# Will this change to a Trainium2 kernel pass its check?

The kernel runs 3 model parts in a row (mamba780, stable3, mt5d) on the 8 cores of one Trainium2 chip. It is written with Tile and Bass and kept as a source tree under src/, which a build step joins into one file. The check builds it, runs it in the instruction-level simulator with the race detector on, and compares the outputs with a reference. The source before the change passes.

## The change

~~~diff
--- a/src/common/consts.py
+++ b/src/common/consts.py
@@ -2,6 +2,7 @@
 from src.common.types import ALU, BF, F32, P
 EPS = (1e-5, 1e-6)
 class Consts:
+    LN_EXP = "natural_log_exp_and_others"
     def __init__(self, core):
         nc, keep = core.nc, core.arena.region("keep")
         self.keep = keep
--- a/src/common/exchange.py
+++ b/src/common/exchange.py
@@ -1,16 +1,16 @@
 from src.common.types import CORES
 GROUP = [list(range(CORES))]
 class Gather:
-    def __init__(self, core, *pairs, patterns=None):
+    def __init__(self, core, *pairs, stream=None):
         self.pairs = pairs
         outs = [dst for dst, _, _ in pairs]
-        with core.tc.collective(replica_groups=GROUP, shared_outs=outs, sems=len(pairs)) as cc:
+        with core.tc.collective(replica_groups=GROUP, shared_outs=outs, sems=len(pairs), stream=stream) as cc:
             incs = [
                 cc.remote_dma_broadcast_einops(dst, src, remote_sem=sem, repeat=pattern or "R p f -> S p R f")
                 for (dst, src, pattern), sem in zip(pairs, cc.sems)
             ]
             for (dst, _, _), sem, inc in zip(pairs, cc.sems, incs):
                 cc.wait_inc(sem, inc, acquire=[dst])
-def gather(core, dst, src, pattern=None):
-    Gather(core, (dst, src, pattern))
+def gather(core, dst, src, pattern=None, stream=None):
+    Gather(core, (dst, src, pattern), stream=stream)
 
--- a/src/common/stream.py
+++ b/src/common/stream.py
@@ -1,5 +1,5 @@
 from concourse import bass
-LONGEST = 2048
+LONGEST = 1536
 def rows_by_partition(src, blocks):
     return src.rearrange("(p j) c -> p j c", j=blocks)
 def rows_by_block(src, width):
--- a/src/main.py
+++ b/src/main.py
@@ -29,7 +29,7 @@
 def tile_stack_mamba780_stable3_mt5d_kernel(tc, ins, outs):
     nc = tc.nc
     with tc.sbuf_pool(name="arena", bufs=1) as sbuf, tc.psum_pool(name="banks", bufs=1) as psum:
-        core = Core(tc, ins, outs, Arena(sbuf, psum), pid=nc.partition_id())
+        core = Core(tc, ins, outs, Arena(sbuf, psum))
         core.consts = Consts(core)
         with tc.manual_schedule():
             schedule.run(core)
--- a/src/mamba780/layer.py
+++ b/src/mamba780/layer.py
@@ -3,6 +3,7 @@
 from src.mamba780 import conv, decay, inproj, mix, outproj
 def front(core, w):
     nc = core.nc
+    nc.scalar.preload_act_table_set(core.consts.LN_EXP)
     xg = inproj.transposed_input(core, w)
     r, spread = inproj.row_scale(core, w)
     dt, step = decay.time_steps(core, w, xg, r)
@@ -21,5 +22,7 @@
     nc.scalar.activation(gate[:], gate[:], ACT.Silu)
     link = mix.masked_link(core, w, u2)
     values = mix.weighted_values(core, w, u2, dt)
-    return mix.mix(core, w, u2, fade, link, values, gate, cols)
+    send = mix.mix(core, w, u2, fade, link, values, gate, cols)
+    nc.scalar.preload_act_table_set(core.consts.LN_EXP)
+    return send
 
--- a/src/mamba780/outproj.py
+++ b/src/mamba780/outproj.py
@@ -21,6 +21,6 @@
     nc.vector.scalar_tensor_tensor(y[:], ps[:], r[:], w.x_cols[:], op0=ALU.mult, op1=ALU.add)
     y0 = core.consts.keep.tile([P, CORES, c.COLS], BF, name="y0")
     gather(core, y0[:], y[:])
-    nc.scalar.dma_start(out=core.outs[0][:, :], in_=y0[:].rearrange("p r f -> p (r f)"))
+    nc.gpsimd.dma_start(out=core.outs[0][:, :], in_=y0[:].rearrange("p r f -> p (r f)"))
     return y0
 
--- a/src/mamba780/plan.py
+++ b/src/mamba780/plan.py
@@ -9,6 +9,12 @@
         self.acts = acts
         self.x = acts.tile([P, c.D], BF, name="m_x")
         stream.load(core, self.x[:], ins["mamba780_x"][:, :])
+        w_u = ins["mamba780_w_u"]
+        self.w_u = mw.tile([P, c.KD, c.VAL], BF, name="m_wu")
+        self.w_pg = mw.tile([P, c.KD, c.PG], BF, name="m_wpg")
+        self.w_z = mw.tile([P, c.KD, c.VAL], BF, name="m_wz")
+        stream.load(core, self.w_pg[:], stream.rows_by_partition(w_u[:, c.INNER : c.INNER + c.PG], c.KD))
+        core.pid = nc.partition_id()
         self.g_a = acts.tile([P, c.KD], BF, name="m_ga")
         stream.small(core, self.g_a[:], ins["mamba780_g_a"].rearrange("(p j) -> p j", j=c.KD))
         self.w_dt = mw.tile([P, c.KD, c.HEADS], BF, name="m_wdt")
@@ -28,12 +34,7 @@
         stream.small(core, self.rows[c.UB * c.TAPS :, :], ins["mamba780_g_o"].rearrange("(m p) -> m p", p=P))
         self.x_cols = acts.tile([P, c.COLS], BF, name="m_xcols")
         stream.small(core, self.x_cols[:], stream.columns(ins["mamba780_x"], core, 0, c.COLS, c.COLS), "gpsimd")
-        self.w_u = mw.tile([P, c.KD, c.VAL], BF, name="m_wu")
-        self.w_pg = mw.tile([P, c.KD, c.PG], BF, name="m_wpg")
-        self.w_z = mw.tile([P, c.KD, c.VAL], BF, name="m_wz")
-        w_u = ins["mamba780_w_u"]
         stream.load(core, self.w_u[:], stream.rows_by_partition(stream.columns(w_u, core, 0, c.VAL, c.VAL), c.KD))
-        stream.load(core, self.w_pg[:], stream.rows_by_partition(w_u[:, c.INNER : c.INNER + c.PG], c.KD))
         stream.load(core, self.w_z[:], stream.rows_by_partition(ins["mamba780_w_z"][:, :], c.KD))
         self.w_o = mw.tile([P, CORES * c.VB, c.COLS], BF, name="m_wo")
         stream.load(core, self.w_o[:], stream.rows_by_block(ins["mamba780_w_o"][:, :], P))
--- a/src/mt5d/layer.py
+++ b/src/mt5d/layer.py
@@ -1,10 +1,7 @@
 from src.common.exchange import Gather
 from src.common.types import BF, CORES, F32, P
-from src.mt5d import attention, mlp, norm, output, selfattn
+from src.mt5d import attention, mlp, norm, output
 from src.mt5d import config as c
-def self_half(core, w, x2, mask, q):
-    h, x = norm.first(core, w, x2)
-    return selfattn.run(core, w, h, x, mask, q)
 def cross_half(core, w, x, keys, values, q):
     h = norm.columns(core, w, x, 1, 1, "t_hc")
     attention.place_queries(core, q, attention.project_queries(core, h, w.w["cq"], 0, "t_cq"))
--- a/src/mt5d/memory.py
+++ b/src/mt5d/memory.py
@@ -23,6 +23,6 @@
     t = w.mem_side.tile
     every_k = t([P, CORES, c.KD * c.MINE_MEM], BF, name="t_ck")
     every_v = t([c.MINE_MEM, CORES, c.D], BF, name="t_cv")
-    Gather(core, (every_k[:], keys[:].rearrange("p m n -> p (m n)"), None), (every_v[:], values[:], None))
+    Gather(core, (every_k[:], keys[:].rearrange("p m n -> p (m n)"), None), (every_v[:], values[:], None), stream="side")
     return every_k, every_v
 
--- a/src/mt5d/selfattn.py
+++ b/src/mt5d/selfattn.py
@@ -25,9 +25,8 @@
     every = t([c.T, 3, CORES, c.COLS], BF, name="t_qkv")
     gather(core, every[:], own[:], "R p n f -> S p n R f")
     return every[:].rearrange("p n r f -> p n (r f)")
-def run(core, w, h, x, mask, q):
+def run(core, w, rows, x, mask, q):
     nc, t = core.nc, w.acts.tile
-    rows = project(core, w, h)
     banks = [core.arena.bank(5 + i, [P, c.KD, c.T], BF, name=f"t_qktps{i}") for i in range(2)]
     for i in range(2):
         for m in range(c.KD):
--- a/src/schedule.py
+++ b/src/schedule.py
@@ -4,48 +4,61 @@
 from src.mt5d import attention as mt5_attention
 from src.mt5d import layer as mt5
 from src.mt5d import memory as mt5_memory
+from src.mt5d import norm as mt5_norm
 from src.mt5d import plan as mt5_plan
 from src.mt5d import selfattn as mt5_self
 from src.stable3 import keys as stable_keys
 from src.stable3 import norm, oproj, qkv, scores, softmax, tables, values
 from src.stable3 import plan as stable_plan
+CHUNK = 5
 def run(core):
     m = mamba_plan.Weights(core)
     s = stable_plan.Weights(core)
     kt = stable_keys.Transposer(core)
     send = mamba.front(core, m)
     every = mamba_out.exchange(core, m, send)
-    kt.pump(6)
     tab = tables.Tables(core, s)
     y0 = mamba_out.project_out(core, m, every)
-    kt.pump(8)
+    kt.pump(CHUNK)
     cached = stable_plan.Values(core)
     x = oproj.doubled(core, s, y0)
     xn = norm.normalized(core, s, y0)
-    kt.pump(3)
     h = norm.transposed(core, s, xn)
     turned = qkv.queries(core, s, tab, h)
     spread = scores.spread_queries(core, s, tab, turned)
+    kt.pump(CHUNK)
     k = qkv.turn_rows(core, s, qkv.project(core, s, h, "k", 5))
     v = qkv.project(core, s, h, "v", 6)
+    out = stable_plan.Output(core)
     own = qkv.own_scores(core, s, turned, k)
-    out = stable_plan.Output(core)
-    kt.pump(stable_keys.UNITS)
-    sc = scores.cache_scores(core, s, kt, spread)
+    sc = scores.CacheScores(core, s, kt, spread)
+    sc.chunk()
+    sc.chunk()
+    for _ in range(4):
+        kt.pump(CHUNK)
+        sc.chunk()
     t = mt5_plan.Weights(core)
+    p, new = softmax.weights(core, s, sc.out, own)
     t.load_qkv()
-    p, new = softmax.weights(core, s, sc, own)
-    mixed = values.mix(core, s, tab, cached, p, new, v)
+    mix = values.Mix(core, s, tab, p, new, v)
+    for i in range(values.CHUNKS):
+        mix.chunk(i, cached)
+        if i:
+            mix.fold(i - 1)
+    mix.fold(values.CHUNKS - 1)
     t.load_memory()
-    x2 = oproj.run(core, s, out, mixed, x)
     for n in ("o", "cq", "co"):
         t.load_square(n)
     t.load_mlp()
+    x2 = oproj.near(core, s, out, mix.out, x)
     mask = mt5_self.causal(core, t)
     q_self, q_cross = (mt5_attention.blank_queries(core, t, n) for n in ("t_qself", "t_qcross"))
+    h, x0 = mt5_norm.first(core, t, x2)
+    rows = mt5_self.project(core, t, h)
+    oproj.far(core, s, out, x, x2)
     keys, vals = mt5_memory.project(core, t)
     keys, vals = mt5_memory.exchange(core, t, keys, vals)
-    xs = mt5.self_half(core, t, x2, mask, q_self)
+    xs = mt5_self.run(core, t, rows, x0, mask, q_self)
     xc = mt5.cross_half(core, t, xs, keys, vals, q_cross)
     mt5.mlp_half(core, t, xc)
 
--- a/src/stable3/oproj.py
+++ b/src/stable3/oproj.py
@@ -7,8 +7,8 @@
     flat = y0[:].rearrange("p r f -> p (r f)")
     width = flat.shape[1]
     x = w.small.tile([c.B, c.D], BF, name="s_x")
-    core.nc.scalar.dma_start(out=x[:, :width], in_=flat[c.FIRST :, :])
-    core.nc.scalar.dma_start(out=x[:, width:], in_=flat[c.FIRST :, : c.D - width])
+    core.nc.gpsimd.dma_start(out=x[:, :width], in_=flat[c.FIRST :, :])
+    core.nc.gpsimd.dma_start(out=x[:, width:], in_=flat[c.FIRST :, : c.D - width])
     return x
 def project(core, w, every, weight, x, first, width, bank, name):
     ps = core.arena.bank(bank, [c.B, width], name=f"s_{name}ps")
@@ -17,16 +17,17 @@
     y = w.late.tile([c.B, width], BF, name=f"s_y{name}")
     core.nc.vector.tensor_tensor(y[:], ps[:], x[:, bass.ds(core.pid * width + first, width)], op=ALU.add)
     return y
-def run(core, w, out, mixed, x):
-    every = w.late.tile([c.E, CORES, c.HEADS * c.B], BF, name="s_every")
+def near(core, w, out, mixed, x):
+    every = w.every = w.late.tile([c.E, CORES, c.HEADS * c.B], BF, name="s_every")
     gather(core, every[:], mixed[:].rearrange("e n b -> e (n b)"))
-    near = project(core, w, every, out.near, x, 0, c.NEAR, 5, "near")
+    own = project(core, w, every, out.near, x, 0, c.NEAR, 5, "near")
     x2 = core.consts.keep.tile([c.B, CORES, c.NEAR], BF, name="x2")
-    gather(core, x2[:], near[:])
-    far = project(core, w, every, out.far, x, c.X2, c.FAR, 6, "far")
+    gather(core, x2[:], own[:])
+    return x2
+def far(core, w, out, x, x2):
+    own = project(core, w, w.every, out.far, x, c.X2, c.FAR, 6, "far")
     rest = w.late.tile([c.B, CORES, c.FAR], BF, name="s_rest")
-    gather(core, rest[:], far[:])
-    core.nc.scalar.dma_start(out=core.outs[1][:, : c.X2], in_=x2[:].rearrange("p r f -> p (r f)"))
-    core.nc.scalar.dma_start(out=core.outs[1][:, c.X2 :], in_=rest[:].rearrange("p r f -> p (r f)"))
-    return x2
+    gather(core, rest[:], own[:], stream="side")
+    core.nc.sync.dma_start(out=core.outs[1][:, : c.X2], in_=x2[:].rearrange("p r f -> p (r f)"))
+    core.nc.sync.dma_start(out=core.outs[1][:, c.X2 :], in_=rest[:].rearrange("p r f -> p (r f)"))
 
--- a/src/stable3/scores.py
+++ b/src/stable3/scores.py
@@ -1,7 +1,8 @@
 from src.common.matmul import BankGroup
-from src.common.types import ACT, ALU, BF, P
+from src.common.types import ACT, ALU, BF, F32, P
 from src.stable3 import config as c
 PAIRS_A_BANK = 16
+PAIRS_A_CHUNK = 8
 def spread_queries(core, w, tables, turned):
     nc = core.nc
     out = w.small.tile([P, len(c.PARTS), c.PAIRS, c.HEADS], BF, name="s_qspread")
@@ -16,24 +17,33 @@
             else:
                 nc.vector.tensor_scalar(out[:, part, :, :], src, mask, None, op0=ALU.mult)
     return out
-def cache_scores(core, w, kt, queries):
-    nc = core.nc
-    out = w.small.tile([P, c.B * c.SLO], name="s_s", dtype=core.consts.ident32[:].dtype)
-    ps = core.arena.bank(5, [P, c.PAIRS, c.COMBOS, c.HEADS], name="s_sps")
-    for bank in range(c.PAIRS // PAIRS_A_BANK):
-        add = BankGroup(nc, PAIRS_A_BANK * c.BLOCKS)
-        for pair in range(bank * PAIRS_A_BANK, (bank + 1) * PAIRS_A_BANK):
+class CacheScores:
+    def __init__(self, core, w, kt, queries):
+        self.core, self.kt, self.queries = core, kt, queries
+        self.out = w.small.tile([P, c.B * c.SLO], F32, name="s_s")
+        self.chunks = 0
+    def chunk(self):
+        pairs = range(self.chunks * PAIRS_A_CHUNK, (self.chunks + 1) * PAIRS_A_CHUNK)
+        bank = pairs[0] // PAIRS_A_BANK
+        if pairs[0] % PAIRS_A_BANK == 0:
+            self.ps = self.core.arena.bank(5 + bank, [P, PAIRS_A_BANK, c.COMBOS, c.HEADS], name=f"s_sps{bank}")
+            self.add = BankGroup(self.core.nc, PAIRS_A_BANK * c.BLOCKS)
+        for pair in pairs:
             for k in range(c.BLOCKS):
                 combos = c.combos(k)
-                add(
-                    ps[:, pair, combos[0] : combos[-1] + 1, :],
-                    kt.block(pair, k),
-                    queries[:, c.FIRST_PART[k] : c.FIRST_PART[k + 1], pair, :],
+                self.add(
+                    self.ps[:, pair % PAIRS_A_BANK, combos[0] : combos[-1] + 1, :],
+                    self.kt.block(pair, k),
+                    self.queries[:, c.FIRST_PART[k] : c.FIRST_PART[k + 1], pair, :],
                 )
-    flat = ps[:].rearrange("p a c n -> p (a c) n")
-    for n in range(c.HEADS):
-        rows = slice(n * c.SHI, (n + 1) * c.SHI)
-        engine = nc.vector.tensor_copy if n % 2 else nc.scalar.copy
-        engine(out[rows, :], flat[rows, :, n])
-    return out
+        self.chunks += 1
+        if pairs[-1] % PAIRS_A_BANK == PAIRS_A_BANK - 1:
+            self._own_heads(bank)
+    def _own_heads(self, bank):
+        nc = self.core.nc
+        flat = self.ps[:].rearrange("p a c n -> p (a c) n")
+        cols = slice(bank * PAIRS_A_BANK * c.COMBOS, (bank + 1) * PAIRS_A_BANK * c.COMBOS)
+        for n in range(c.HEADS):
+            rows = slice(n * c.SHI, (n + 1) * c.SHI)
+            (nc.vector.tensor_copy if n % 2 else nc.scalar.copy)(self.out[rows, cols], flat[rows, :, n])
 
--- a/src/stable3/values.py
+++ b/src/stable3/values.py
@@ -1,45 +1,54 @@
 from src.common.matmul import BankGroup
 from src.common.types import ALU, BF, F32, P
 from src.stable3 import config as c
-PAIRS_A_BANK = 8
-def mix(core, w, tables, values, p, new, v):
-    nc, t, parts = core.nc, w.late.tile, len(c.PARTS)
-    diag = t([c.B, c.HEADS, c.B], BF, name="s_pdiag")
-    for n in range(c.HEADS):
-        nc.vector.tensor_scalar(diag[:, n, :], core.consts.ident[: c.B, : c.B], new[:, n : n + 1], None, op0=ALU.mult)
-    total = core.arena.bank(1, [c.E, c.B, c.HEADS], name="s_lps")
-    add = BankGroup(nc, c.SLO + c.HEADS)
-    by_slo = p[:].rearrange("p (b s) n -> p s b n", s=c.SLO)
-    for s in range(c.SLO):
-        add(total[:], core.consts.ones[:, : c.E], by_slo[:, s, :, :])
-    for n in range(c.HEADS):
-        add(total[:, :, n], core.consts.ones[: c.B, : c.E], diag[:, n, :])
-    folded = core.arena.over("s_qspread", [P, c.PAIRS, parts, c.HEADS], BF, name="s_pv")
-    by_pair = p[:].rearrange("p (a c) n -> p a c n", c=c.COMBOS)
-    for group in range(c.PAIRS // PAIRS_A_BANK):
-        ps = core.arena.bank(2 + group % 3, [P, PAIRS_A_BANK, parts, c.HEADS], name=f"s_pvps{group}")
-        add = BankGroup(nc, PAIRS_A_BANK * c.BLOCKS)
-        pairs = range(group * PAIRS_A_BANK, (group + 1) * PAIRS_A_BANK)
-        for i, pair in enumerate(pairs):
+PAIRS_A_CHUNK = 8
+CHUNKS = c.PAIRS // PAIRS_A_CHUNK
+class Mix:
+    def __init__(self, core, w, tables, p, new, v):
+        nc, t, parts = core.nc, w.late.tile, len(c.PARTS)
+        self.core, self.tables, self.w = core, tables, w
+        self.by_pair = p[:].rearrange("p (a c) n -> p a c n", c=c.COMBOS)
+        diag = t([c.B, c.HEADS, c.B], BF, name="s_pdiag")
+        for n in range(c.HEADS):
+            nc.vector.tensor_scalar(diag[:, n, :], core.consts.ident[: c.B, : c.B], new[:, n : n + 1], None, op0=ALU.mult)
+        total = core.arena.bank(1, [c.E, c.B, c.HEADS], name="s_lps")
+        add = BankGroup(nc, c.SLO + c.HEADS)
+        by_slo = p[:].rearrange("p (b s) n -> p s b n", s=c.SLO)
+        for s in range(c.SLO):
+            add(total[:], core.consts.ones[:, : c.E], by_slo[:, s, :, :])
+        for n in range(c.HEADS):
+            add(total[:, :, n], core.consts.ones[: c.B, : c.E], diag[:, n, :])
+        self.inverse = t([c.E, c.B, c.HEADS], F32, name="s_linv")
+        nc.vector.reciprocal(self.inverse[:], total[:])
+        self.folded = core.arena.over("s_qspread", [P, c.PAIRS, parts, c.HEADS], BF, name="s_pv")
+        self.sums = core.arena.bank(0, [c.E, c.PAIRS, 2, c.HEADS], name="s_ops")
+        self.add = BankGroup(nc, c.HEADS + CHUNKS * parts)
+        by_b = self.sums[:].rearrange("e a b n -> e (a b) n")
+        for n in range(c.HEADS):
+            self.add(by_b[:, :, n], v[:, n, :], diag[:, n, :])
+        self.out = t([c.E, c.HEADS, c.B], BF, name="s_mix")
+    def chunk(self, i, values):
+        core, nc, parts = self.core, self.core.nc, len(c.PARTS)
+        ps = core.arena.bank(2 + i % 3, [P, PAIRS_A_CHUNK, parts, c.HEADS], name=f"s_pvps{i}")
+        add = BankGroup(nc, PAIRS_A_CHUNK * c.BLOCKS)
+        first = i * PAIRS_A_CHUNK
+        pairs = slice(first, first + PAIRS_A_CHUNK)
+        for j in range(PAIRS_A_CHUNK):
             for k in range(c.BLOCKS):
                 combos = c.combos(k)
                 add(
-                    ps[:, i, c.FIRST_PART[k] : c.FIRST_PART[k + 1], :],
-                    values.block(pair, k),
-                    by_pair[:, pair, combos[0] : combos[-1] + 1, :],
+                    ps[:, j, c.FIRST_PART[k] : c.FIRST_PART[k + 1], :],
+                    values.block(first + j, k),
+                    self.by_pair[:, first + j, combos[0] : combos[-1] + 1, :],
                 )
-        mask = tables.holds[:].unsqueeze(1).unsqueeze(3).to_broadcast([P, PAIRS_A_BANK, parts, c.HEADS])
-        nc.vector.tensor_tensor(folded[:, pairs[0] : pairs[-1] + 1, :, :], ps[:], mask, op=ALU.mult)
-    sums = core.arena.bank(0, [c.E, c.PAIRS, 2, c.HEADS], name="s_ops")
-    add = BankGroup(nc, parts + c.HEADS)
-    for part, (k, combo) in enumerate(c.PARTS):
-        add(sums[:, :, combo // c.SLO, :], tables.fold[:, k, :], folded[:, :, part, :])
-    by_b = sums[:].rearrange("e a b n -> e (a b) n")
-    for n in range(c.HEADS):
-        add(by_b[:, :, n], v[:, n, :], diag[:, n, :])
-    inverse = t([c.E, c.B, c.HEADS], F32, name="s_linv")
-    nc.vector.reciprocal(inverse[:], total[:])
-    out = t([c.E, c.HEADS, c.B], BF, name="s_mix")
-    nc.vector.tensor_tensor(out[:].rearrange("e n b -> e b n"), by_b, inverse[:], op=ALU.mult)
-    return out
+        mask = self.tables.holds[:].unsqueeze(1).unsqueeze(3).to_broadcast([P, PAIRS_A_CHUNK, parts, c.HEADS])
+        nc.vector.tensor_tensor(self.folded[:, pairs, :, :], ps[:], mask, op=ALU.mult)
+    def fold(self, i):
+        nc, first = self.core.nc, i * PAIRS_A_CHUNK
+        pairs, bs = slice(first, first + PAIRS_A_CHUNK), slice(2 * first, 2 * (first + PAIRS_A_CHUNK))
+        for part, (k, combo) in enumerate(c.PARTS):
+            self.add(self.sums[:, pairs, combo // c.SLO, :], self.tables.fold[:, k, :], self.folded[:, pairs, part, :])
+        by_b = self.sums[:].rearrange("e a b n -> e (a b) n")
+        dst = self.out[:].rearrange("e n b -> e b n")[:, bs, :]
+        nc.vector.tensor_tensor(dst, by_b[:, bs, :], self.inverse[:, bs, :], op=ALU.mult)
 
~~~

## Review

The diff keeps `core.arena.over("s_qspread", ...)` in `src/stable3/values.py` and splits the score tile requested from PSUM bank 5 in `src/stable3/scores.py` into tiles at bank `5 + bank`. From those names, this look asks where in `src/` regions, overlays and banks are requested.

~~~text
$ grep -rnE 'region\(|\.over\(|\.bank\(|def (bank|over|region|tile)|free\(|release' src
src/main.py:29:def tile_stack_mamba780_stable3_mt5d_kernel(tc, ins, outs):
src/stable3/norm.py:28:        ps = core.arena.bank(bank, [P, blocks, P], BF, name=f"s_xt{bank}")
src/stable3/values.py:10:    total = core.arena.bank(1, [c.E, c.B, c.HEADS], name="s_lps")
src/stable3/values.py:17:    folded = core.arena.over("s_qspread", [P, c.PAIRS, parts, c.HEADS], BF, name="s_pv")
src/stable3/values.py:20:        ps = core.arena.bank(2 + group % 3, [P, PAIRS_A_BANK, parts, c.HEADS], name=f"s_pvps{group}")
src/stable3/values.py:33:    sums = core.arena.bank(0, [c.E, c.PAIRS, 2, c.HEADS], name="s_ops")
src/stable3/tables.py:23:        ps = core.arena.bank(7, [P, c.BLOCKS, c.E], BF, name="s_foldps")
src/stable3/plan.py:8:        region = core.arena.region("wqkv")
src/stable3/plan.py:9:        small = self.small = core.arena.region("l2")
src/stable3/plan.py:10:        self.late = core.arena.region("l2b")
src/stable3/plan.py:37:        self.core, self.at = core, core.arena.region("kt").at
src/stable3/plan.py:47:        region = core.arena.region("vc")
src/stable3/plan.py:51:                region = core.arena.region("vlast")
src/stable3/plan.py:61:        region = core.arena.region("so")
src/stable3/scores.py:9:        ps = core.arena.bank(2 + k % 3, [P, c.PAIRS, 2, c.HEADS], name=f"s_qsps{k}")
src/stable3/scores.py:22:    ps = core.arena.bank(5, [P, c.PAIRS, c.COMBOS, c.HEADS], name="s_sps")
src/stable3/softmax.py:8:    ps = core.arena.bank(2, [c.B, c.HEADS, c.SHI], name="s_maxps")
src/stable3/softmax.py:21:    ps = core.arena.bank(3, [P, c.B], name="s_maxrow")
src/stable3/qkv.py:7:    ps = core.arena.bank(4, [c.E, c.HEADS, c.B], name="s_qps")
src/stable3/qkv.py:12:    ps = core.arena.bank(7, [c.E, c.B, c.HEADS], name="s_qtps")
src/stable3/qkv.py:18:    ps = core.arena.bank(bank, [c.B, c.HEADS, c.E], name=f"s_{name}ps")
src/stable3/qkv.py:35:    ps = core.arena.bank(4, [c.B, c.HEADS, c.E], BF, name="s_qrowps")
src/stable3/oproj.py:14:    ps = core.arena.bank(bank, [c.B, width], name=f"s_{name}ps")
src/stable3/keys.py:23:            ps = self.core.arena.bank(self.done % 2, [P, PER_BANK, P], BF, name=f"s_ktps{self.done}")
src/mamba780/mix.py:7:    ps = core.arena.bank(6, [P, c.T], name="m_linkps")
src/mamba780/mix.py:14:    ps = core.arena.bank(2, [P, c.VB, P], BF, name="m_valps")
src/mamba780/mix.py:31:    ps = core.arena.bank(3, [P, c.VB, c.T], name="m_mixps")
src/mamba780/mix.py:42:    total = core.arena.bank(6, [P, 1], name="m_sqps")
src/mamba780/inproj.py:10:        ps = a.bank(bank, [P, count, c.T], BF, name=f"m_xt{bank}")
src/mamba780/inproj.py:23:    ps = a.bank(6, [P, c.T], F32, name="m_rps")
src/mamba780/inproj.py:30:    ps = core.arena.bank(6, [P, rows + rows % 2], BF, name="m_rowps")
src/mamba780/inproj.py:36:    ps = core.arena.bank(bank, [P, blocks, c.T], F32, name=name)
src/mamba780/decay.py:8:    ps = core.arena.bank(6, [P, c.HEADS], F32, name="m_dtps")
src/mamba780/decay.py:20:    ps = a.bank(6, [P, c.HEADS], F32, name="m_runps")
src/mamba780/decay.py:26:        ps = a.bank(bank, [P, len(heads), c.T], F32, name=f"m_runb{bank}")
src/mamba780/plan.py:8:        mw, acts = core.arena.region("mw"), core.arena.region("l1")
src/mamba780/conv.py:18:        ps = a.bank(bank, [P, len(blocks), c.T], name=f"m_conv{bank}")
src/mamba780/outproj.py:15:    ps = core.arena.bank(4, [P, c.COLS], name="m_yps")
src/common/arena.py:28:    def tile(self, shape, dtype=BF, name=None):
src/common/arena.py:37:    def region(self, name):
(64 lines in all)
~~~

The printed lines include requests such as `src/stable3/values.py:33` (`s_ops` on bank 0) and `src/stable3/keys.py:23` (banks 0 and 1); which regions share bytes is not shown. `region` and `tile` are at `src/common/arena.py:28-37`. How does that file place the regions, and what bytes do `l2`, `l2b`, `kt`, `l1`, `mw` and `so` cover?

~~~text
$ cat -n src/common/arena.py | sed -n '1,80p'
1	from src.common.types import BF, BYTES, F32
2	BANK = 2048
3	SBUF_PLAN = {
4	    "kt": (0, 71_680),
5	    "vc": (71_680, 51_200),
6	    "vlast": (61_440, 10_240),
7	    "l1": (71_680, 51_200),
8	    "wqkv": (122_880, 38_400),
9	    "so": (122_880, 20_480),
10	    "l2b": (143_360, 17_920),
11	    "mw": (161_280, 33_952),
12	    "l2": (161_280, 33_952),
13	    "keep": (195_232, 17_248),
14	    "tw": (0, 61_440),
15	    "tm": (71_680, 51_200),
16	    "l3": (161_280, 33_952),
17	}
18	def size_of(shape, dtype):
19	    need = BYTES[dtype]
20	    for n in shape[1:]:
21	        need *= n
22	    return -(-need // 32) * 32
23	class Region:
24	    def __init__(self, arena, name):
25	        self.arena, self.name = arena, name
26	        self.at, self.size = SBUF_PLAN[name]
27	        self.end = self.at + self.size
28	    def tile(self, shape, dtype=BF, name=None):
29	        need = size_of(shape, dtype)
30	        assert self.at + need <= self.end, f"region {self.name} is full at {name}: {need} > {self.end - self.at}"
31	        offset, self.at = self.at, self.at + need
32	        return self.arena.place(offset, shape, dtype, name)
33	class Arena:
34	    def __init__(self, sbuf, psum):
35	        self.sbuf, self.psum = sbuf, psum
36	        self.places = {}
37	    def region(self, name):
38	        return Region(self, name)
39	    def place(self, offset, shape, dtype, name):
40	        self.places[name] = (offset, size_of(shape, dtype))
41	        return self.sbuf.tile(list(shape), dtype, offset=offset, name=name)
42	    def over(self, old, shape, dtype=BF, name=None):
43	        at, size = self.places[old]
44	        assert size_of(shape, dtype) <= size, f"{name} does not fit over {old}"
45	        return self.place(at, shape, dtype, name)
46	    def bank(self, first, shape, dtype=F32, name=None):
47	        return self.psum.tile(list(shape), dtype, offset=first * BANK, name=name)
~~~

`src/common/arena.py:3-17` gives every range: `l2`, `mw` and `l3` all start at 161280, `tw` lies in `kt`, `tm` equals `l1` and `vc`, and `vlast` lies in the end of `kt`. The diff moves `oproj.far`, which reads `s_x`, behind `mt5_norm.first`. Which tiles does `src/stable3/plan.py` place in `l2`, `l2b`, `so`, `kt` and `vlast`, at what sizes?

~~~text
$ cat -n src/stable3/plan.py | sed -n '1,75p'
1	from src.common import stream
2	from src.common.types import BF, P
3	from src.stable3 import config as c
4	CHUNK = 16
5	class Weights:
6	    def __init__(self, core):
7	        ins, nc = core.ins, core.nc
8	        region = core.arena.region("wqkv")
9	        small = self.small = core.arena.region("l2")
10	        self.late = core.arena.region("l2b")
11	        self.w = {}
12	        for n in ("q", "k", "v"):
13	            w = self.w[n] = region.tile([P, c.KD, c.COLS], BF, name="s_w" + n)
14	            for first, blocks in c.GROUPS:
15	                rows = ins["stable3_w_" + n][first * P : (first + blocks) * P, :]
16	                stream.load(core, w[:, first : first + blocks, :], stream.rows_by_partition(rows, blocks))
17	        self.gains = small.tile([P, 2, c.KD], BF, name="s_gains")
18	        for i, n in enumerate(("g_a", "b_a")):
19	            for first, blocks in c.GROUPS:
20	                src = ins["stable3_" + n][first * P : (first + blocks) * P].rearrange("(p j) -> p j", j=blocks)
21	                stream.small(core, self.gains[:, i, first : first + blocks], src, "gpsimd")
22	        self.turn = small.tile([c.E, 3], BF, name="s_turn")
23	        nc.gpsimd.memset(self.turn[:, 0:1], 1.0)
24	        nc.gpsimd.memset(self.turn[:, 1:], 0.0)
25	        cos, sin = (ins["stable3_" + n].rearrange("o e -> e o") for n in ("cos", "sin"))
26	        h = c.HALF
27	        for rows, col, src in ((0, 0, cos), (h, 0, cos), (h, 1, sin), (0, 2, sin)):
28	            stream.small(core, self.turn[rows : rows + h, col : col + 1], src, "gpsimd")
29	        self.angles = small.tile([c.B, 2, c.HALF], BF, name="s_angles")
30	        for i, n in enumerate(("cos", "sin")):
31	            stream.small(core, self.angles[:, i, :], ins["stable3_" + n][0, :].partition_broadcast(c.B), "gpsimd")
32	def cache_view(cache, first, count):
33	    return cache[first : first + count].rearrange("b h (p s) e -> (h p) b (s e)", s=c.SLO)
34	SLOT = CHUNK * c.SLO * c.E * 2
35	class Keys:
36	    def __init__(self, core):
37	        self.core, self.at = core, core.arena.region("kt").at
38	        self.raw = []
39	        for i in range(c.B // CHUNK):
40	            t = core.arena.place(self.at + (i + 1) * SLOT, [P, CHUNK, c.SLO * c.E], BF, f"s_kin{i}")
41	            stream.load(core, t[:], cache_view(core.ins["stable3_k_past"], i * CHUNK, CHUNK))
42	            self.raw.append(t)
43	    def transposed_chunk(self, i):
44	        return self.core.arena.place(self.at + i * SLOT, [P, CHUNK // 2 * c.BLOCKS, P], BF, f"s_kt{i}")
45	class Values:
46	    def __init__(self, core):
47	        region = core.arena.region("vc")
48	        self.chunks = []
49	        for i in range(c.B // CHUNK):
50	            if i == c.B // CHUNK - 1:
51	                region = core.arena.region("vlast")
52	            t = region.tile([P, CHUNK, c.SLO * c.E], BF, name=f"s_v{i}")
53	            stream.load(core, t[:], cache_view(core.ins["stable3_v_past"], i * CHUNK, CHUNK))
54	            self.chunks.append(t)
55	    def block(self, pair, k):
56	        first = pair * 2 % CHUNK
57	        t = self.chunks[pair * 2 // CHUNK]
58	        return t[:, first : first + 2, :].rearrange("p b f -> p (b f)")[:, k * P : (k + 1) * P]
59	class Output:
60	    def __init__(self, core):
61	        region = core.arena.region("so")
62	        w_o = core.ins["stable3_w_o"]
63	        self.near = region.tile([c.E, c.D // c.E, c.NEAR], BF, name="s_wnear")
64	        self.far = region.tile([c.E, c.D // c.E, c.FAR], BF, name="s_wfar")
65	        for t, first, width in ((self.near, 0, c.NEAR), (self.far, c.X2, c.FAR)):
66	            src = stream.columns(w_o, core, first, width, width).rearrange("(h e) c -> e h c", e=c.E)
67	            stream.load(core, t[:], src)
~~~

`src/stable3/plan.py:9-31` shows `l2` starting with `s_gains`, `s_turn` and `s_angles`; `s_x` follows later through `w.small`. Lines 45-54 put the last value tile over the last key tile. For the `s_x` hazard: which region does `w.acts` of `mt5d` use, and what does `mt5_plan.Weights` place in it and in `tw` and `tm`?

~~~text
$ cat -n src/mt5d/plan.py | sed -n '1,60p'
1	from src.common import stream
2	from src.common.types import BF, CORES, P
3	from src.mt5d import config as c
4	class Weights:
5	    def __init__(self, core):
6	        self.core, ins = core, core.ins
7	        self.region, self.mem_side = core.arena.region("tw"), core.arena.region("tm")
8	        self.acts = core.arena.region("l3")
9	        self.w = {}
10	        self.gains = core.consts.keep.tile([P, 3, c.KD], BF, name="t_gains")
11	        for i, n in enumerate(("g_a", "g_c", "g_m")):
12	            stream.small(core, self.gains[:, i, :], ins["mt5d_" + n].rearrange("(p j) -> p j", j=c.KD), "gpsimd")
13	    def load_qkv(self):
14	        w = self.w["qkv"] = self.region.tile([P, 3, c.KD, c.COLS], BF, name="t_wqkv")
15	        for i, n in enumerate("qkv"):
16	            stream.load(self.core, w[:, i, :, :], stream.rows_by_partition(self.core.ins["mt5d_w_" + n][:, :], c.KD))
17	    def load_memory(self):
18	        self.mem = self.mem_side.tile([c.MINE_MEM, c.D], BF, name="t_mem")
19	        stream.load(self.core, self.mem[:], self.core.ins["mt5d_mem"][:, :])
20	        for n in ("ck", "cv"):
21	            self._square(n, True)
22	    def load_square(self, n):
23	        self._square(n, n == "cq")
24	    def load_mlp(self):
25	        core = self.core
26	        for n in ("gate", "up"):
27	            w = self.w[n] = self.region.tile([P, c.KD, c.HID], BF, name="t_w" + n)
28	            stream.load(core, w[:], stream.rows_by_partition(core.ins["mt5d_w_" + n][:, :], c.KD))
29	        w = self.w["down"] = self.region.tile([P, CORES * c.HB, c.COLS], BF, name="t_wdown")
30	        stream.load(core, w[:], stream.rows_by_block(core.ins["mt5d_w_down"][:, :], P))
31	    def _square(self, n, by_partition):
32	        w = self.w[n] = self.region.tile([P, c.KD, c.D], BF, name="t_w" + n)
33	        src = self.core.ins["mt5d_w_" + n][:, :]
34	        view = stream.rows_by_partition(src, c.KD) if by_partition else stream.rows_by_block(src, P)
35	        stream.load(self.core, w[:], view)
~~~

The diff calls `mt5_norm.first` and `mt5_self.project` ahead of `oproj.far`, which still reads `s_x` in `l2`; whether that is safe is not yet shown. Which tiles does `src/mt5d/norm.py` allocate in `first`, in which region, order and size, and which of them would lie at the bytes where `l2` lies?

~~~text
$ cat -n src/mt5d/norm.py | sed -n '1,60p'
1	from concourse import bass
2	from src.common import norms
3	from src.common.transpose import transpose_blocks
4	from src.common.types import ALU, BF, F32, P
5	from src.mt5d import config as c
6	def first(core, w, x2):
7	    nc, t = core.nc, w.acts.tile
8	    flat = x2[:].rearrange("p r f -> p (r f)")
9	    total, r = t([c.T, 1], F32, name="t_ss"), t([c.T, 1], F32, name="t_r")
10	    junk = t([c.T, c.D], BF, name="t_junk")
11	    norms.square_sum(core, total[:], flat, junk[:])
12	    norms.inv_root(core, r[:], total[:], c.D, c.EPS)
13	    xn = t([c.T, c.D], BF, name="t_xn")
14	    nc.vector.tensor_scalar(xn[:], flat, r[:], None, op0=ALU.mult)
15	    mine = bass.ds(core.pid * c.MINE, c.MINE)
16	    raw = core.arena.bank(2, [P, c.KD, c.T], BF, name="t_xtps")
17	    transpose_blocks(core, raw, flat, range(c.KD), stride=c.KD)
18	    x = t([P, c.KD, c.MINE], F32, name="t_x0")
19	    nc.vector.tensor_copy(x[:], raw[:, :, mine])
20	    scaled = core.arena.bank(3, [P, c.KD, c.T], BF, name="t_xnps")
21	    transpose_blocks(core, scaled, xn, range(c.KD), stride=c.KD)
22	    h = t([P, c.KD, c.T], BF, name="t_h")
23	    nc.vector.tensor_tensor(h[:], scaled[:], gain(w, 0, c.T), op=ALU.mult)
24	    return h, x
25	def gain(w, i, n):
26	    return w.gains[:, i, :].unsqueeze(2).to_broadcast([P, c.KD, n])
27	def columns(core, w, x, i, bank, name):
28	    nc, t = core.nc, w.acts.tile
29	    squares = t([P, c.KD, c.MINE], F32, name=name + "sq")
30	    nc.vector.tensor_tensor(squares[:], x[:], x[:], op=ALU.mult)
31	    ps = core.arena.bank(bank, [P, c.MINE], name=name + "ps")
32	    for j in range(c.KD):
33	        nc.tensor.matmul(ps[:], lhsT=core.consts.ones32[:], rhs=squares[:, j, :], start=j == 0, stop=j == c.KD - 1)
34	    r = t([P, c.MINE], F32, name=name + "r")
35	    norms.inv_root(core, r[:], ps[:], c.D, c.EPS)
36	    scaled = t([P, c.KD, c.MINE], F32, name=name + "xr")
37	    nc.vector.tensor_tensor(scaled[:], x[:], r[:].unsqueeze(1).to_broadcast([P, c.KD, c.MINE]), op=ALU.mult)
38	    h = t([P, c.KD, c.MINE], BF, name=name)
39	    nc.vector.tensor_tensor(h[:], scaled[:], gain(w, i, c.MINE), op=ALU.mult)
40	    return h
~~~

`mt5d` uses `l3` at 161280 for `w.acts`. `norm.first` places `t_ss`, `t_r`, `t_junk`, `t_xn`, `t_x0` and `t_h` there, so `l3` tiles now precede the read of `s_x` in `oproj.far`. For the bytes of `s_x`, this grep of `src/stable3` asks for the `small` tiles and for the constants that size them.

~~~text
$ grep -rnE 'small\.tile|= w\.small|small$|^[A-Z][A-Za-z_0-9, ]* = |over\(' src/stable3
src/stable3/norm.py:5:PIECE = 512
src/stable3/norm.py:7:    nc, t = core.nc, w.small.tile
src/stable3/norm.py:24:    gains = w.small.tile([P, 2, c.KD], F32, name="s_gains32")
src/stable3/norm.py:26:    h = w.small.tile([P, c.KD, c.B], BF, name="s_h")
src/stable3/config.py:2:B = 96
src/stable3/config.py:3:FIRST = P - B
src/stable3/config.py:4:D = 2560
src/stable3/config.py:5:HEADS = 32 // CORES
src/stable3/config.py:6:E = 80
src/stable3/config.py:7:COLS = HEADS * E
src/stable3/config.py:8:GROUPS = ((0, 8), (8, 4), (12, 8))
src/stable3/config.py:9:KD = 20
src/stable3/config.py:10:HALF = 10
src/stable3/config.py:11:SLO = 4
src/stable3/config.py:12:SHI = 32
src/stable3/config.py:13:PAIRS = B // 2
src/stable3/config.py:14:BLOCKS = 5
src/stable3/config.py:15:COMBOS = 8
src/stable3/config.py:16:SCALE = 0.111803399
src/stable3/config.py:17:EPS = 1e-6
src/stable3/config.py:18:NEAR = 96
src/stable3/config.py:19:FAR = 224
src/stable3/config.py:20:X2 = CORES * NEAR
src/stable3/config.py:23:PARTS = [(k, combo) for k in range(BLOCKS) for combo in combos(k)]
src/stable3/config.py:24:FIRST_PART = [sum(len(combos(j)) for j in range(k)) for k in range(BLOCKS + 1)]
src/stable3/values.py:4:PAIRS_A_BANK = 8
src/stable3/values.py:17:    folded = core.arena.over("s_qspread", [P, c.PAIRS, parts, c.HEADS], BF, name="s_pv")
src/stable3/tables.py:7:        self.w, small = w, w.small
src/stable3/tables.py:8:        grid = small.tile([P, c.BLOCKS, c.COMBOS], F32, name="s_grid")
src/stable3/tables.py:16:        self.holds = small.tile([P, len(c.PARTS)], F32, name="s_holds")
src/stable3/tables.py:20:        self.spread = small.tile([c.E, c.COMBOS, c.E], BF, name="s_spread")
src/stable3/tables.py:22:        self.fold = small.tile([P, c.BLOCKS, c.E], BF, name="s_fold")
src/stable3/tables.py:32:        shifts = small.tile([c.E, 2, c.E], F32, name="s_shifts")
src/stable3/tables.py:38:        out32 = small.tile([c.E, c.E], F32, name="s_turn32")
src/stable3/tables.py:42:        out = small.tile([c.E, c.E], BF, name="s_turnm")
src/stable3/plan.py:4:CHUNK = 16
src/stable3/plan.py:17:        self.gains = small.tile([P, 2, c.KD], BF, name="s_gains")
src/stable3/plan.py:22:        self.turn = small.tile([c.E, 3], BF, name="s_turn")
src/stable3/plan.py:29:        self.angles = small.tile([c.B, 2, c.HALF], BF, name="s_angles")
src/stable3/plan.py:34:SLOT = CHUNK * c.SLO * c.E * 2
(53 lines in all)
~~~

The `l3` side needs the same: `src/mt5d/plan.py:8` makes it `w.acts`, and `src/mt5d/norm.py:6-22` allocates from it. Which constants and which `w.acts` tiles does `src/mt5d` hold, so that the bytes of `causal`, `blank_queries`, `norm.first` and `project` can be set against `s_x`?

~~~text
$ grep -rnE 'acts\.tile|[^a-z_]t\(\[|^[A-Z][A-Za-z_0-9, ]* = |mem_side|^def ' src/mt5d
src/mt5d/selfattn.py:8:def causal(core, w):
src/mt5d/selfattn.py:9:    nc, t = core.nc, w.acts.tile
src/mt5d/selfattn.py:10:    later = t([c.T, c.T], BF, name="t_later")
src/mt5d/selfattn.py:15:    pick = t([c.T, c.ROWS // c.MINE, c.MINE], BF, name="t_pick")
src/mt5d/selfattn.py:19:def project(core, w, h):
src/mt5d/selfattn.py:20:    nc, t = core.nc, w.acts.tile
src/mt5d/selfattn.py:23:    own = t([c.T, 3, c.COLS], BF, name="t_qkvown")
src/mt5d/selfattn.py:25:    every = t([c.T, 3, CORES, c.COLS], BF, name="t_qkv")
src/mt5d/selfattn.py:28:def run(core, w, h, x, mask, q):
src/mt5d/selfattn.py:29:    nc, t = core.nc, w.acts.tile
src/mt5d/selfattn.py:36:    keys = t([P, c.KD, c.T], BF, name="t_k")
src/mt5d/norm.py:6:def first(core, w, x2):
src/mt5d/norm.py:7:    nc, t = core.nc, w.acts.tile
src/mt5d/norm.py:9:    total, r = t([c.T, 1], F32, name="t_ss"), t([c.T, 1], F32, name="t_r")
src/mt5d/norm.py:10:    junk = t([c.T, c.D], BF, name="t_junk")
src/mt5d/norm.py:13:    xn = t([c.T, c.D], BF, name="t_xn")
src/mt5d/norm.py:18:    x = t([P, c.KD, c.MINE], F32, name="t_x0")
src/mt5d/norm.py:22:    h = t([P, c.KD, c.T], BF, name="t_h")
src/mt5d/norm.py:25:def gain(w, i, n):
src/mt5d/norm.py:27:def columns(core, w, x, i, bank, name):
src/mt5d/norm.py:28:    nc, t = core.nc, w.acts.tile
src/mt5d/norm.py:29:    squares = t([P, c.KD, c.MINE], F32, name=name + "sq")
src/mt5d/norm.py:34:    r = t([P, c.MINE], F32, name=name + "r")
src/mt5d/norm.py:36:    scaled = t([P, c.KD, c.MINE], F32, name=name + "xr")
src/mt5d/norm.py:38:    h = t([P, c.KD, c.MINE], BF, name=name)
src/mt5d/config.py:2:T = 96
src/mt5d/config.py:3:MINE = T // CORES
src/mt5d/config.py:4:D = 768
src/mt5d/config.py:5:KD = D // P
src/mt5d/config.py:6:HEADS = 12
src/mt5d/config.py:7:E = 64
src/mt5d/config.py:8:GROUPS = 2
src/mt5d/config.py:9:ROWS = HEADS // GROUPS * MINE
src/mt5d/config.py:10:MEM = 640
src/mt5d/config.py:11:MINE_MEM = MEM // CORES
src/mt5d/config.py:12:HID = 2048 // CORES
src/mt5d/config.py:13:HB = HID // P
src/mt5d/config.py:14:COLS = D // CORES
src/mt5d/config.py:15:SCALE = 0.125
src/mt5d/config.py:16:EPS = 1e-6
(81 lines in all)
~~~

`s_x` follows `s_gains` 96, `s_turn` 32, `s_angles` 64 and the `tables.py` tiles in `l2`; the cut listing leaves its exact offset open. In `l3`, `t_junk`, `t_xn` and `t_qkv` alone are 1536+1536+4608 bytes. What do the docs say happens when a tile at a given offset overlaps one that is still read later under `manual_schedule`?

~~~text
$ grep -rnE 'overlap|manual_schedule|offset=|[Dd]eadlock|released? ' docs
(library or docs, not printed)
~~~

The listing points to `docs/trainium-docs/programming-models/02-tile.md`: its section near line 48 says offset tiles may overlap and that Tile makes a new tile's first write wait for earlier tiles on those bytes. From that pointer: when does an earlier tile count as released, and what follows if it is read after the later tile is written?

~~~text
$ cat -n docs/trainium-docs/programming-models/02-tile.md | sed -n '46,100p'
(library or docs, not printed)
~~~

`02-tile.md:48` says a new tile's first write waits for the last use of tiles written earlier on its bytes, and line 62 names a compile stop for one instruction that reads the old and writes the new. What matters now is whether the bytes meet. Which tiles of `src/stable3/tables.py` precede `s_x` in `l2`, and how many bytes does each take?

~~~text
$ cat -n src/stable3/tables.py | sed -n '1,60p'
1	from src.common.transpose import transpose
2	from src.common.types import ALU, BF, F32, P
3	from src.stable3 import config as c
4	class Tables:
5	    def __init__(self, core, w):
6	        nc, ident = core.nc, core.consts.ident
7	        self.w, small = w, w.small
8	        grid = small.tile([P, c.BLOCKS, c.COMBOS], F32, name="s_grid")
9	        nc.gpsimd.memset(grid[:], 1.0)
10	        steps = [[P, c.BLOCKS], [-c.E, c.COMBOS]]
11	        nc.gpsimd.affine_select(out=grid[:], in_=grid[:], pattern=steps, compare_op=ALU.is_ge, fill=0.0, base=0, channel_multiplier=1)
12	        steps = [[-P, c.BLOCKS], [c.E, c.COMBOS]]
13	        nc.gpsimd.affine_select(
14	            out=grid[:], in_=grid[:], pattern=steps, compare_op=ALU.is_ge, fill=0.0, base=c.E - 1, channel_multiplier=-1
15	        )
16	        self.holds = small.tile([P, len(c.PARTS)], F32, name="s_holds")
17	        for k in range(c.BLOCKS):
18	            combos = c.combos(k)
19	            nc.gpsimd.tensor_copy(self.holds[:, c.FIRST_PART[k] : c.FIRST_PART[k + 1]], grid[:, k, combos[0] : combos[-1] + 1])
20	        self.spread = small.tile([c.E, c.COMBOS, c.E], BF, name="s_spread")
21	        nc.gpsimd.tensor_copy(self.spread[:], ident[: c.E, : c.E].unsqueeze(1).to_broadcast([c.E, c.COMBOS, c.E]))
22	        self.fold = small.tile([P, c.BLOCKS, c.E], BF, name="s_fold")
23	        ps = core.arena.bank(7, [P, c.BLOCKS, c.E], BF, name="s_foldps")
24	        for k in range(c.BLOCKS):
25	            transpose(core, ps[:, k, :], self.spread_block(k))
26	        nc.scalar.copy(self.fold[:], ps[:])
27	        self.turn = self._turn(core)
28	    def spread_block(self, k):
29	        return self.spread[:].rearrange("e c f -> e (c f)")[:, k * P : (k + 1) * P]
30	    def _turn(self, core):
31	        nc, small, h = core.nc, self.w.small, c.HALF
32	        shifts = small.tile([c.E, 2, c.E], F32, name="s_shifts")
33	        nc.gpsimd.memset(shifts[:], 0.0)
34	        for i, (base, fill) in enumerate(((-h, -1.0), (h, 1.0))):
35	            nc.gpsimd.affine_select(
36	                out=shifts[:, i, :], in_=shifts[:, i, :], pattern=[[-1, c.E]], compare_op=ALU.not_equal, fill=fill, base=base, channel_multiplier=1
37	            )
38	        out32 = small.tile([c.E, c.E], F32, name="s_turn32")
39	        nc.vector.tensor_scalar(out32[:], core.consts.ident32[: c.E, : c.E], self.w.turn[:, 0:1], None, op0=ALU.mult)
40	        for i in range(2):
41	            nc.vector.scalar_tensor_tensor(out32[:], shifts[:, i, :], self.w.turn[:, i + 1 : i + 2], out32[:], op0=ALU.mult, op1=ALU.add)
42	        out = small.tile([c.E, c.E], BF, name="s_turnm")
43	        nc.vector.tensor_copy(out[:], out32[:])
44	        return out
~~~

`tables.py:8-42` gives 160, `s_holds`, 1280, 800, 640, 320 and 160 bytes, so `s_x` starts at 192+160+64+1280+800+640+320+160=3616 if `PARTS` has 12 entries, and ends at 8736. In `l3`, `blank_queries` from the diff comes before `norm.first`: which tiles does `src/mt5d/attention.py` place, from which region, and with which shapes?

~~~text
$ grep -rnE 'acts|[^a-z_]t\(|tile\(|def |memset' src/mt5d/attention.py
8:def blank_queries(core, w, name):
9:    out = w.acts.tile([P, c.GROUPS, 3 * WIDE], BF, name=name)
10:    core.nc.gpsimd.memset(out[:], 0.0)
12:def place_queries(core, out, src):
19:def project_queries(core, h, weight, bank, name):
24:def attend(core, w, q, keys, values, banks, name, mask=None):
25:    nc, t = core.nc, w.acts.tile
39:    pt = t([size, blocks, rows], BF, name=name + "pt")
53:    out = t([P, c.KD, c.MINE], BF, name=name + "out")
58:def add_projection(core, w, x, mixed, weight, bank, name):
64:    out = w.acts.tile([P, c.KD, c.MINE], F32, name=name)
~~~

`attention.py:9` places each blank query as `[P, GROUPS, 3 * WIDE]` in `w.acts`; the value of `WIDE` was not printed. `t_h` then starts at 3776 plus two such tiles, inside `s_x` when those take under 4960 bytes. `src/main.py` runs the schedule under `tc.manual_schedule`: does Tile keep each engine's program order there, and does it report a cycle?

~~~text
$ grep -rnE 'manual_schedule|Deadlock detected|program order|last use' docs/trainium-docs/programming-models/02-tile.md
(library or docs, not printed)
~~~

`02-tile.md` answers it: without `engines=` every engine issues in written order (line 184), and an instruction that needs a slot freed only by a later one on its engine stops the compile as a deadlock (line 206). `WIDE` stays unread. The open question for the check is whether the build meets that cycle between `t_h` or its neighbours in `l3` and `s_x` in `l2`.

## Verdict

1. The change splits `oproj.run` and writes `norm.first` and `mt5_self.project` before `oproj.far`, whose vector add reads `s_x`. Before, both adds on `s_x` preceded these `l3` tiles.
2. `arena.py:12` and `arena.py:16` start `l2` and `l3` at 161280. In `l2`, `s_x` starts at 192+160+64+1280+800+640+320+160=3616, taking 12 entries in `PARTS`, and has 2560*2=5120 bytes, to 8736.
3. In `l3`, `t_later` and `t_pick` take 192+160, then come two blank queries of unread width q, `t_ss` and `t_r` 32 each, `t_junk` and `t_xn` 1536 each, `t_x0` 288. So `t_h` starts at 3776+2q and lies on `s_x` for 2q below 4960; larger queries would themselves reach `s_x`.
4. `02-tile.md:48` makes the first write of `t_h` wait for the last use of `s_x`. That is the `nc.vector.tensor_tensor` in `far`. `norm.py:23` writes `t_h` on `nc.vector` too, ahead of it.
5. `main.py` uses `tc.manual_schedule`; lines 184 and 206 keep the written order and stop the compile on such a cycle. This weighs most.
6. Still open: the `side` stream counts, PSUM bank 0 in `Mix.fold`, the later partition id, the key pump count against `vlast`, and the DMA queue moves. `s_every` in `l2b` and `s_wfar` in `so` lie below `l3`.

Forecast: deadlock.

## The check

~~~text
tile_stack_mamba780_stable3_mt5d.py: 39 modules, 1268 lines
E   concourse.bass_interp.DeadlockException: Deadlock detected!
E   Tile t_junk_1802 (needed by I-1803, InstActivation from src/common/norms.py:7) is waiting for a slot of tag 'offset=164000 bytes=1536 bufs=1 align_bytes=32' of pool 'arena' (bufs=1); live tiles on the bytes of that tag's free slots: s_x_606.
E   Tile t_qkv_1835 (needed by I-1836, InstRemoteDMABroadcastHostgenTriggerAnt from src/common/exchange.py:7) is waiting for a slot of tag 'offset=169088 bytes=4608 bufs=1 align_bytes=32' of pool 'arena' (bufs=1); live tiles on the bytes of that tag's free slots: s_x_606.
E   If tiles on the same bytes must be live at the same time, give one of them other bytes, for example with offset= or a larger ring window.
Core 0 deadlocked waiting for tile slot t_junk_1802 (space=SB, bytes=196608, tag=Some("offset=164000 bytes=1536 bufs=1 align_bytes=32_arena_95")) in I-1803
Core 0 deadlocked waiting for tile slot t_qkv_1835 (space=SB, bytes=589824, tag=Some("offset=169088 bytes=4608 bufs=1 align_bytes=32_arena_95")) in I-1836
(cores stuck: [0]; every core's waits and its program are in check.log)
1 failed
~~~

## Finding the cause

The message confirms a stop on `s_x`: `t_junk` at 164000 for 1536 bytes and `t_qkv` at 169088 for 4608 bytes both wait for `s_x`. `t_qkv` ends at 173696. A later place in `l2` could clear both: which `small` tiles, and of which sizes, does `src/stable3/norm.py` place after `s_x`, and does it read `s_x`?

~~~text
$ cat -n src/stable3/norm.py | sed -n '1,50p'
1	from src.common import norms
2	from src.common.transpose import transpose_blocks
3	from src.common.types import ACT, ALU, BF, F32, P
4	from src.stable3 import config as c
5	PIECE = 512
6	def normalized(core, w, y0):
7	    nc, t = core.nc, w.small.tile
8	    flat = y0[:].rearrange("p r f -> p (r f)")
9	    pieces = c.D // PIECE
10	    stats = t([P, pieces, 6], F32, name="s_stats")
11	    own = flat.shape[1] // PIECE
12	    for i in range(own):
13	        nc.vector.bn_stats(stats[:, i, :], flat[:, i * PIECE : (i + 1) * PIECE])
14	    nc.vector.tensor_copy(stats[:, own:, :], stats[:, : pieces - own, :])
15	    moments = t([P, 2], F32, name="s_moments")
16	    nc.vector.bn_aggr(moments[:], stats[:].rearrange("p a b -> p (a b)"))
17	    r = t([P, 1], F32, name="s_r")
18	    norms.inv_root(core, r[:], moments[:, 1:2], 1, c.EPS)
19	    out = t([P, flat.shape[1]], BF, name="s_xn")
20	    nc.vector.tensor_scalar(out[:], flat, moments[:, 0:1], r[:], op0=ALU.subtract, op1=ALU.mult)
21	    return out
22	def transposed(core, w, xn):
23	    nc = core.nc
24	    gains = w.small.tile([P, 2, c.KD], F32, name="s_gains32")
25	    nc.vector.tensor_copy(gains[:], w.gains[:])
26	    h = w.small.tile([P, c.KD, c.B], BF, name="s_h")
27	    for (first, blocks), bank in zip(c.GROUPS[:2], (2, 3)):
28	        ps = core.arena.bank(bank, [P, blocks, P], BF, name=f"s_xt{bank}")
29	        cols = xn[:, first * P : (first + blocks) * P]
30	        transpose_blocks(core, ps, cols, range(blocks), stride=blocks)
31	        for j in range(blocks):
32	            for kk in {first + j, c.GROUPS[2][0] + j} if first == 0 else {first + j}:
33	                g, b, src = gains[:, 0, kk : kk + 1], gains[:, 1, kk : kk + 1], ps[:, j, c.FIRST :]
34	                if kk % 2:
35	                    nc.scalar.activation(h[:, kk, :], src, ACT.Identity, bias=b, scale=g)
36	                else:
37	                    nc.vector.tensor_scalar(h[:, kk, :], src, g, b, op0=ALU.mult, op1=ALU.add)
38	    return h
~~~

`norm.py` never names `s_x`; its tiles add 128+32+32+3072+160+3840 bytes, which alone ends short of 173696, and `s_qspread` follows. Where does `src/` name `doubled`, `s_x`, or a `small` tile from queries and scores, so that a later call can be shown to clear `t_qkv` without a new reader in between?

~~~text
$ grep -rnE 'doubled|"s_x"|small\.tile|oproj\.|spread_queries|\bx\b, (x2|x)\)' src
src/stable3/norm.py:7:    nc, t = core.nc, w.small.tile
src/stable3/norm.py:24:    gains = w.small.tile([P, 2, c.KD], F32, name="s_gains32")
src/stable3/norm.py:26:    h = w.small.tile([P, c.KD, c.B], BF, name="s_h")
src/stable3/layer.py:5:    x = oproj.doubled(core, w, y0)
src/stable3/layer.py:8:    spread = scores.spread_queries(core, w, tab, turned)
src/stable3/layer.py:17:    core.live["x2"] = oproj.run(core, w, out, mixed, x)
src/stable3/tables.py:8:        grid = small.tile([P, c.BLOCKS, c.COMBOS], F32, name="s_grid")
src/stable3/tables.py:16:        self.holds = small.tile([P, len(c.PARTS)], F32, name="s_holds")
src/stable3/tables.py:20:        self.spread = small.tile([c.E, c.COMBOS, c.E], BF, name="s_spread")
src/stable3/tables.py:22:        self.fold = small.tile([P, c.BLOCKS, c.E], BF, name="s_fold")
src/stable3/tables.py:32:        shifts = small.tile([c.E, 2, c.E], F32, name="s_shifts")
src/stable3/tables.py:38:        out32 = small.tile([c.E, c.E], F32, name="s_turn32")
src/stable3/tables.py:42:        out = small.tile([c.E, c.E], BF, name="s_turnm")
src/stable3/plan.py:17:        self.gains = small.tile([P, 2, c.KD], BF, name="s_gains")
src/stable3/plan.py:22:        self.turn = small.tile([c.E, 3], BF, name="s_turn")
src/stable3/plan.py:29:        self.angles = small.tile([c.B, 2, c.HALF], BF, name="s_angles")
src/stable3/scores.py:6:def spread_queries(core, w, tables, turned):
src/stable3/scores.py:8:    out = w.small.tile([P, len(c.PARTS), c.PAIRS, c.HEADS], BF, name="s_qspread")
src/stable3/scores.py:23:        self.out = w.small.tile([P, c.B * c.SLO], F32, name="s_s")
src/stable3/softmax.py:5:    nc, t = core.nc, w.small.tile
src/stable3/softmax.py:15:    nc, t = core.nc, w.small.tile
src/stable3/qkv.py:6:    nc, t = core.nc, w.small.tile
src/stable3/qkv.py:20:    out = w.small.tile([c.B, c.HEADS, c.E], BF if name == "v" else F32, name=f"s_{name}")
src/stable3/qkv.py:24:    nc, t, half = core.nc, w.small.tile, c.HALF
src/stable3/qkv.py:34:    nc, t = core.nc, w.small.tile
src/stable3/oproj.py:6:def doubled(core, w, y0):
src/stable3/oproj.py:9:    x = w.small.tile([c.B, c.D], BF, name="s_x")
src/stable3/oproj.py:27:def far(core, w, out, x, x2):
src/schedule.py:24:    x = oproj.doubled(core, s, y0)
src/schedule.py:28:    spread = scores.spread_queries(core, s, tab, turned)
src/schedule.py:53:    x2 = oproj.near(core, s, out, mix.out, x)
src/schedule.py:58:    oproj.far(core, s, out, x, x2)
~~~

`src/schedule.py:24`, `:53` and `:58` are the places that carry `s_x`; `src/stable3/layer.py` also calls `oproj.doubled`, and `src/schedule.py` does not import that file in the diff. An open point is the new `stream="side"`, used by the diff in two gathers: where does `lib/concourse/tile.py` name `stream`?

~~~text
$ grep -rnE stream lib/concourse/tile.py
(library or docs, not printed)
~~~

What the streams order stays open here. Another part of the change that could still fail is the split key pumping. In `src/stable3/keys.py`, does a chunk of scores in `src/schedule.py` read blocks only after the pumps that fill them?

~~~text
$ cat -n src/stable3/keys.py | sed -n '1,50p'
1	from src.common.transpose import transpose
2	from src.common.types import BF, P
3	from src.stable3 import config as c
4	from src.stable3 import plan
5	PER_BANK = 8
6	CHUNK_BLOCKS = plan.CHUNK // 2 * c.BLOCKS
7	UNITS = c.PAIRS * c.BLOCKS // PER_BANK
8	class Transposer:
9	    def __init__(self, core):
10	        self.core, self.keys = core, plan.Keys(core)
11	        self.done, self.chunks = 0, []
12	    def block(self, pair, k):
13	        i = pair * c.BLOCKS + k
14	        return self.chunks[i // CHUNK_BLOCKS][:, i % CHUNK_BLOCKS, :]
15	    def pump(self, units):
16	        nc = self.core.nc
17	        for _ in range(min(units, UNITS - self.done)):
18	            first = self.done * PER_BANK
19	            chunk, at = divmod(first, CHUNK_BLOCKS)
20	            if at == 0:
21	                self.chunks.append(self.keys.transposed_chunk(chunk))
22	            flat = self.keys.raw[chunk][:].rearrange("p b f -> p (b f)")
23	            ps = self.core.arena.bank(self.done % 2, [P, PER_BANK, P], BF, name=f"s_ktps{self.done}")
24	            for j in range(PER_BANK):
25	                transpose(self.core, ps[:, j, :], flat[:, (at + j) * P : (at + j + 1) * P])
26	            dst = self.chunks[chunk][:, at : at + PER_BANK, :]
27	            (nc.scalar.copy if self.done % 5 in (1, 3) else nc.vector.tensor_copy)(dst, ps[:])
28	            self.done += 1
~~~

`keys.py` gives 96/2*5/8=30 units and 16/2*5/8=5 per chunk; the diff's six pumps of 5 match, two before the first two score chunks and one before each later chunk, so that order is closed. Bank and stream questions stay open. Does placing `s_x` after `s_qspread` end the wait of `t_junk` and `t_qkv`?

Tile's scheduler stops at the build: `t_junk` (164000, 1536 bytes) and `t_qkv` (169088, 4608 bytes) wait for bytes of `s_x`. `src/stable3/oproj.py:9` places `s_x` at 161280+3616=164896, up to 170016, and both ranges meet it. The change splits `oproj.run`, and `src/schedule.py` puts `mt5_norm.first` and `mt5_self.project` before `oproj.far`, whose vector add is the last use of `s_x`. The vector engine keeps the written order and reaches that add only after the work of `norm.first`, which needs `t_junk`. Calling `doubled` after `spread_queries` puts `s_x` behind 3616+128+32+32+3072+160+3840+4608=15488 bytes at least, past 12416, where `t_qkv` ends, with the same total in `l2`.

~~~diff
--- a/src/schedule.py
+++ b/src/schedule.py
@@ -21,11 +21,11 @@
     y0 = mamba_out.project_out(core, m, every)
     kt.pump(CHUNK)
     cached = stable_plan.Values(core)
-    x = oproj.doubled(core, s, y0)
     xn = norm.normalized(core, s, y0)
     h = norm.transposed(core, s, xn)
     turned = qkv.queries(core, s, tab, h)
     spread = scores.spread_queries(core, s, tab, turned)
+    x = oproj.doubled(core, s, y0)
     kt.pump(CHUNK)
     k = qkv.turn_rows(core, s, qkv.project(core, s, h, "k", 5))
     v = qkv.project(core, s, h, "v", 6)
~~~

The build likely gets past the tile-slot cycle, since `t_junk` and `t_qkv` no longer meet `s_x`, and the kernel likely passes. The side stream and the bank use in `Mix.fold` were not read to the end, so a failure of the run from them remains possible.

~~~text
tile_stack_mamba780_stable3_mt5d.py: 39 modules, 1268 lines
Relative error of output 0 in the simulator: 4.059e-03
Relative error of output 1 in the simulator: 5.106e-03
Relative error of output 2 in the simulator: 7.867e-03
1 passed
~~~

The fix was run again with one part left out at a time (lines of the changed kernel):
- src/schedule.py:24: needed; without it: E   AssertionError: region l2 is full at s_p: 3072 > 1280
- src/schedule.py:29: needed; without it: E   NameError: name 'x' is not defined

## Why

`src/schedule.py` writes `mt5_norm.first` and `mt5_self.project` ahead of `oproj.far`, whose vector add still reads `s_x`. Regions `l2` and `l3` both start at 161280, and `s_x`, at 164896 to 170016, shared bytes with `t_junk` and `t_qkv`. The vector work of `norm.first`, written before that add, needs `t_r`, computed from the square sum that also writes `t_junk`. Tile's scheduler stopped the build with `t_junk` and `t_qkv` waiting for `s_x`. Calling `oproj.doubled` after `spread_queries` put `s_x` past `t_qkv`, and that run passed. The runs do not isolate whether either tile alone would have stopped it.

Here the build stopped where `l3` tiles on the bytes of `s_x` were written ahead of its last read, and the kernel passed where that read came first or `s_x` lay clear of those tiles.

Read before the verdict: src/common/arena.py:1-80, src/stable3/plan.py:1-75, src/mt5d/plan.py:1-60, src/mt5d/norm.py:1-60, docs/trainium-docs/programming-models/02-tile.md:46-100, src/stable3/tables.py:1-60.
